# Will this change to a Trainium2 kernel pass its check?

The kernel runs 3 model parts in a row (switch, bloom560, glmedge) on the 8 cores of one Trainium2 chip. It is written with Tile and Bass and kept as a source tree under src/, which a build step joins into one file. The check builds it, runs it in the instruction-level simulator with the race detector on, and compares the outputs with a reference. The source before the change passes.

## The change

~~~diff
--- a/src/bloom560/load.py
+++ b/src/bloom560/load.py
@@ -1,10 +1,11 @@
 def load_qkv(k):
-    st, a, ins = k.stream, k.a, k.ins
+    st, a, got = k.stream, k.a, []
     for i, name in enumerate("qkv"):
-        w = ins[f"bloom560_w_{name}"]
-        st.load(a.wraw2, a.wraw2[:, i, :, :], w[0:768, :].rearrange("(p k) c -> p k c", p=128))
-        st.load(a.wext2, a.wext2[0:42, i, :, :], w[768:1020, :].rearrange("(p k) c -> p k c", p=42))
-        st.load(a.wext2, a.wext2[42:43, i, 0:4, :], w[1020:1024, :].rearrange("(p k) c -> p k c", p=1))
+        w = k.ins[f"bloom560_w_{name}"]
+        got.append(st.load(a.wraw2, a.wraw2[:, i, :, :], w[0:768, :].rearrange("(p k) c -> p k c", p=128)))
+        got.append(st.load(a.wext2, a.wext2[0:42, i, :, :], w[768:1020, :].rearrange("(p k) c -> p k c", p=42)))
+        got.append(st.load(a.wext2, a.wext2[42:43, i, 0:4, :], w[1020:1024, :].rearrange("(p k) c -> p k c", p=1)))
+    return got
 def load_out_projection(k):
     w = k.ins["bloom560_w_o"][:, :].rearrange("(k p) c -> p k c", p=128)
     for h in range(2):
--- a/src/bloom560/prepare.py
+++ b/src/bloom560/prepare.py
@@ -2,6 +2,7 @@
 from src.common import columns
 from src.common.arena import BF
 from src.common.kernel import ACTF, ALU
+from src.common.stream import landed
 def zero(k):
     a, g = k.a, k.nc.gpsimd
     return k.pool(g.memset(a.wext2[:, :, 4:6, :], 0.0))
@@ -11,7 +12,7 @@
     v.memset(a.qa2[64:128, :], 0.0)
     v.memset(a.qb2[0:64, :], 0.0)
     k.dve(v.memset(a.v2[:, :, :, 64:65], 1.0))
-def alongside(k):
+def alongside(k, loaded):
     a, g, v, s, pool, dve, act = k.a, k.nc.gpsimd, k.nc.vector, k.nc.scalar, k.pool, k.dve, k.act
     ints = a.alibi2[:, 1, :].bitcast(a.counti.dtype)
     pool.wait(v, pool(g.iota(ints, pattern=[[1, 1024]], base=-896, channel_multiplier=-1)))
@@ -24,6 +25,10 @@
         out = a.alibi2[:, h, :]
         last = g.affine_select(out=out, in_=out, pattern=[[-1, 1024]], compare_op=ALU.is_ge, fill=-BIG, base=896, channel_multiplier=1)
     pool(last)
+    for _ in range(4):
+        yield
+    for engine in (s, v):
+        landed(engine, *loaded)
     scaled = None
     for t in range(KIN + 1):
         if scaled is not None:
--- a/src/bloom560/sections.py
+++ b/src/bloom560/sections.py
@@ -37,9 +37,9 @@
         prepare.pad(k)
         warm(k, 3, 10)
         rest(k, "z2t")
-        load.load_up(k, (2, 3))
+        load.load_up(k, (1, 2, 3))
         load.load_row_biases(k)
-        load.load_down(k, range(4))
+        load.load_down(k, (0, 1))
         attention.attention(k)
 def project(k):
     nc = k.nc
@@ -51,6 +51,7 @@
     ):
         touch(k, pe="wo2 wu2_0 wu2_1 wu2_2 wu2_3 wd2_0 wd2_1", act="hid2", dve="z3 h3t")
         rest(k, "mix2")
+        load.load_down(k, (2, 3))
         glm_load.load_gate_up(k)
         outproj.begin(k)
         warm(k, 2, 4)
--- a/src/switch/sections.py
+++ b/src/switch/sections.py
@@ -91,8 +91,6 @@
         act="ps zeros junk_s rr h1",
         dve="ps gown mown rank sel pos16 selg gall mall sums mine owner split nrow nrowb cnt row16 val compact count comb expand h1 rr colv ba2 bx2",
     ):
-        rest(k, "mix1b")
-        bloom_load.load_qkv(k)
         masked = route.masks(k)
         outproj.begin(k)
         touch(k, pe="wo1", act="sent", dve="h1", bank=6, spare=5)
@@ -123,11 +121,12 @@
         warm(k, 6, 2)
         tail = k.pool(nc.gpsimd.memset(a.hid1[:, :, experts.SLOTS :], 0.0))
         rest(k, "sent")
+        got_qkv = bloom_load.load_qkv(k)
         got_down = load.load_expert(k, "down")
         bloom_load.load_out_projection(k)
-        bloom_load.load_up(k, (0, 1))
+        bloom_load.load_up(k, (0,))
         ready = experts.compaction(k)
-        aside = chain(prepare.alongside(k), route.overflow(k))
+        aside = chain(prepare.alongside(k, got_qkv), route.overflow(k))
         hid = experts.gate_up(k, ready, aside)
         for _ in aside:
             pass
~~~

## Review

The diff moves load_qkv from before route.masks to after rest(k, "sent"), and passes its handles to prepare.alongside. Which lines of src/ define or use landed, rest, touch, wraw2, wext2, alongside and the load calls that the diff names?

~~~text
$ grep -rnE 'def landed|landed\(|def rest|def touch|wraw2|wext2|alongside|load_qkv|load_up\(|load_down\(|mix1b|prepare\.zero' src
src/bloom560/sections.py:15:        pe="ps comb back_in ident z2 zeros vrows vquads wraw2 ba2 wext2 bx2",
src/bloom560/sections.py:40:        load.load_up(k, (2, 3))
src/bloom560/sections.py:42:        load.load_down(k, range(4))
src/bloom560/sections.py:59:        glm_load.load_down(k)
src/bloom560/plan.py:6:    **stack(WQ2, ("wraw2", [3, 6, 128], BF), ("wqkv2", [6, 3, 128], BF), end=A0),
src/bloom560/plan.py:7:    **stack(WU2 + 16_384, ("wext2", [3, 6, 128], BF), end=WU2 + 21_504),
src/bloom560/prepare.py:7:    return k.pool(g.memset(a.wext2[:, :, 4:6, :], 0.0))
src/bloom560/prepare.py:14:def alongside(k):
src/bloom560/prepare.py:32:            dve(v.scalar_tensor_tensor(out, a.wext2[0:43, :, t - 1, :], columns.ext(a, "bloom560_g_a", t - 1), out, op0=ALU.mult, op1=ALU.add))
src/bloom560/prepare.py:34:            scaled = act(s.activation(a.wqkv2[:, t, :, :], a.wraw2[:, :, t, :], ACTF.Copy, scale=columns.six(a, "bloom560_g_a", t)))
src/bloom560/prepare.py:42:            nc.tensor.matmul(out, a.wraw2[:, m, t, :], a.ba2[:, t : t + 1], start=t == 0, stop=False)
src/bloom560/prepare.py:44:            last = nc.tensor.matmul(out, a.wext2[0:43, m, t, :], a.bx2[0:43, t : t + 1], start=False, stop=t == KIN - 1)
src/bloom560/load.py:1:def load_qkv(k):
src/bloom560/load.py:5:        st.load(a.wraw2, a.wraw2[:, i, :, :], w[0:768, :].rearrange("(p k) c -> p k c", p=128))
src/bloom560/load.py:6:        st.load(a.wext2, a.wext2[0:42, i, :, :], w[768:1020, :].rearrange("(p k) c -> p k c", p=42))
src/bloom560/load.py:7:        st.load(a.wext2, a.wext2[42:43, i, 0:4, :], w[1020:1024, :].rearrange("(p k) c -> p k c", p=1))
src/bloom560/load.py:12:def load_up(k, chunks):
src/bloom560/load.py:17:def load_down(k, chunks):
src/switch/sections.py:15:        act="ps x1all junk_s r1 colv h1t qf1 k1 v1 s1 negm1 p1 pt1 mix1b",
src/switch/sections.py:16:        dve="ps counti row16 colv x1all junk_v r1 h1t side k1 qf1 qa1 qb1 bias_a bias_b s1 negm1 pt1 rec1 nat1 mix1b",
src/switch/sections.py:17:        pool=constants.ALL + " w_raw six wext2 v1 got1a wo1",
src/switch/sections.py:73:        prepare.zero(k)
src/switch/sections.py:94:        rest(k, "mix1b")
src/switch/sections.py:95:        bloom_load.load_qkv(k)
src/switch/sections.py:118:        act="ps zeros colv hc relu1 eo back wraw2 wqkv2",
src/switch/sections.py:119:        dve="ps colv cnt ncmax flag hc relu1 hid1 eo back alibi2 wqkv2 wext2",
src/switch/sections.py:128:        bloom_load.load_up(k, (0, 1))
src/switch/sections.py:130:        aside = chain(prepare.alongside(k), route.overflow(k))
src/switch/plan.py:16:    **stack(A0 + 22_016, ("mix1b", [8, 64], BF)),
src/switch/attention.py:50:        return spread(a.mix1a[0:64, :, 64 * g : 64 * g + 64] if g < 2 else a.mix1b[64:128, :, :], i, n, turned)
src/schedule.py:14:        exchange(k, [(a.got1a[0:64], a.mix1a[0:64]), (a.got1b[64:128], a.mix1b[64:128])], rearrange=HEADS)
src/common/warm.py:6:def touch(k, pe="", act="", dve="", bank=7, spare=6):
src/common/stream.py:25:def landed(engine, *tickets):
src/common/stream.py:28:def rest(k, name):
src/glmedge/load.py:8:def load_down(k):
~~~

The grep showed landed and rest in src/common/stream.py, touch in src/common/warm.py, and load_qkv at src/switch/sections.py:95. Open hazards: the act and dve lists at lines 118-119, which name wraw2 and wext2, the dropped rest, wd2 and wu2 memory, queue order, semaphore counts. What order do sections and loads have here?

~~~text
$ cat -n src/switch/sections.py | sed -n '62,141p'
62	        x.rstd(2)
63	        x.rstd(3)
64	        for i in range(4, 8):
65	            x.scale(i)
66	            if i % 2:
67	                x.turn(i // 2)
68	        k.dve.wait(nc.gpsimd, k.dve.n)
69	        ones = k.pool(nc.gpsimd.memset(a.v1[:, :, :, 64:65], 1.0))
70	        late = constants.build(k)
71	        k.pool.wait(nc.gpsimd, k.pool(nc.gpsimd.memset(a.got1a[:], 0.0)))
72	        k.pool.wait(nc.gpsimd, k.pool(nc.gpsimd.memset(a.wo1[64:128, 4:8, :], 0.0)))
73	        prepare.zero(k)
74	        keys = [qkv.keys(k, 0, first_k, on_act=True)]
75	        queries = qkv.queries(k, 0, first_q, on_act=True)
76	        for b in range(3):
77	            x.out(1, b)
78	        second_k = qkv.project(k, qkv.K, 1, x)
79	        k.pool.wait(nc.vector, first)
80	        own = qkv.own(k, 0, queries)
81	        keys.append(qkv.keys(k, 1, second_k, on_act=True))
82	        for ticket in got_b:
83	            nc.vector.wait_ge(*ticket)
84	        k.pool.wait(nc.tensor, got_w[qkv.V])
85	        attention.Attention(k, x, ones, {0: [*keys, (k.dve, own)]}, late).run()
86	def dispatch(k):
87	    a = k.a
88	    with section(
89	        k, "switch_dispatch",
90	        pe="ps ident selg compact xo got1a got1b wo1 sel h1 zeros below mown owner mine ones split blocks nrowb six eight sloperow",
91	        act="ps zeros junk_s rr h1",
92	        dve="ps gown mown rank sel pos16 selg gall mall sums mine owner split nrow nrowb cnt row16 val compact count comb expand h1 rr colv ba2 bx2",
93	    ):
94	        rest(k, "mix1b")
95	        bloom_load.load_qkv(k)
96	        masked = route.masks(k)
97	        outproj.begin(k)
98	        touch(k, pe="wo1", act="sent", dve="h1", bank=6, spare=5)
99	        counted = route.count(k, masked)
100	        outproj.project_own(k, 0)
101	        route.sender(k, counted)
102	        outproj.project_own(k, 1)
103	        route.gated(k)
104	        ready = route.receiver(k)
105	        outproj.select(k, outproj.project_shared(k))
106	        finished(k, k.act, "sent")
107	        finished(k, k.dve, "sent")
108	        warm(k, 6, 2)
109	        rows = columns.turn_rest(k, a.bank(7)[:, 420:])
110	        route.turn(k, ready)
111	        columns.copy_rest(k, a.bank(7)[:, 420:], rows)
112	        warm(k, 6, 6)
113	def expert(k):
114	    nc, a = k.nc, k.a
115	    with section(
116	        k, "switch_experts",
117	        pe="ps sent_in compact hc w_e_gate w_e_up hid1 w_e_down expand eo zeros",
118	        act="ps zeros colv hc relu1 eo back wraw2 wqkv2",
119	        dve="ps colv cnt ncmax flag hc relu1 hid1 eo back alibi2 wqkv2 wext2",
120	        pool="hid1 alibi2",
121	    ):
122	        touch(k, pe="compact", act="hc relu1", dve="hid1", spare=5)
123	        warm(k, 6, 2)
124	        tail = k.pool(nc.gpsimd.memset(a.hid1[:, :, experts.SLOTS :], 0.0))
125	        rest(k, "sent")
126	        got_down = load.load_expert(k, "down")
127	        bloom_load.load_out_projection(k)
128	        bloom_load.load_up(k, (0, 1))
129	        ready = experts.compaction(k)
130	        aside = chain(prepare.alongside(k), route.overflow(k))
131	        hid = experts.gate_up(k, ready, aside)
132	        for _ in aside:
133	            pass
134	        experts.expand(k, hid, experts.down(k, hid, tail, got_down))
135	        warm(k, 2, 4)
~~~

Lines 94-95 and 125-128 show the old and new load positions; the section lists name wraw2 under act and wext2 under dve. What do rest, landed and load in src/common/stream.py wait on and increment?

~~~text
$ cat -n src/common/stream.py | sed -n '1,60p'
1	RING = 12
2	class Stream:
3	    def __init__(self, tc):
4	        self.queue = tc.nc.sync
5	        self.ring = [tc.alloc_semaphore(f"load{i}") for i in range(RING)]
6	        self.next, self.counts, self.done = 0, [0] * RING, {}
7	    def reset(self):
8	        self.counts, self.done = [0] * RING, {}
9	    def load(self, tensor, out, in_):
10	        i = self.next
11	        self.next = (i + 1) % RING
12	        sem = self.ring[i]
13	        if self.counts[i]:
14	            self.queue.wait_ge(sem, self.counts[i])
15	        self.queue.dma_start(out=out, in_=in_).then_inc(sem, 16)
16	        self.counts[i] += 16
17	        self.done.setdefault((sem, self.counts[i]), []).append(tensor[:])
18	        return sem, self.counts[i]
19	def bunch(k, loads):
20	    for _, out, in_ in loads:
21	        k.nc.scalar.dma_start(out=out, in_=in_).then_inc(k.bunch, 16)
22	    ticket = k.bunch, 16 * len(loads)
23	    k.stream.done.setdefault(ticket, []).extend(tensor[:] for tensor, _, _ in loads)
24	    return ticket
25	def landed(engine, *tickets):
26	    for sem, count in tickets:
27	        engine.wait_ge(sem, count)
28	def rest(k, name):
29	    k.stream.load(getattr(k.a, name), k.a.first_column(name)[64:65, :], k.ins["bloom560_b_o"][0:1].unsqueeze(0))
~~~

From the alongside and zero matches of the first grep: which engines read wraw2 and wext2 in src/bloom560/prepare.py, in what order, and where do the four yields and the landed waits of the diff fall?

~~~text
$ cat -n src/bloom560/prepare.py | sed -n '1,56p'
1	from src.bloom560.config import BIG, KIN
2	from src.common import columns
3	from src.common.arena import BF
4	from src.common.kernel import ACTF, ALU
5	def zero(k):
6	    a, g = k.a, k.nc.gpsimd
7	    return k.pool(g.memset(a.wext2[:, :, 4:6, :], 0.0))
8	def pad(k):
9	    a, v = k.a, k.nc.vector
10	    k.act.wait(v, k.act.n)
11	    v.memset(a.qa2[64:128, :], 0.0)
12	    v.memset(a.qb2[0:64, :], 0.0)
13	    k.dve(v.memset(a.v2[:, :, :, 64:65], 1.0))
14	def alongside(k):
15	    a, g, v, s, pool, dve, act = k.a, k.nc.gpsimd, k.nc.vector, k.nc.scalar, k.pool, k.dve, k.act
16	    ints = a.alibi2[:, 1, :].bitcast(a.counti.dtype)
17	    pool.wait(v, pool(g.iota(ints, pattern=[[1, 1024]], base=-896, channel_multiplier=-1)))
18	    dve.wait(v, dve(v.tensor_scalar_mul(a.alibi2[:, 0, :], ints, columns.slope(a, 0))))
19	    yield
20	    scaled = dve(v.tensor_scalar_mul(a.alibi2[:, 1, :], ints, columns.slope(a, 1)))
21	    yield
22	    dve.wait(g, scaled)
23	    for h in range(2):
24	        out = a.alibi2[:, h, :]
25	        last = g.affine_select(out=out, in_=out, pattern=[[-1, 1024]], compare_op=ALU.is_ge, fill=-BIG, base=896, channel_multiplier=1)
26	    pool(last)
27	    scaled = None
28	    for t in range(KIN + 1):
29	        if scaled is not None:
30	            act.wait(v, scaled)
31	            out = a.wqkv2[0:43, t - 1, :, :]
32	            dve(v.scalar_tensor_tensor(out, a.wext2[0:43, :, t - 1, :], columns.ext(a, "bloom560_g_a", t - 1), out, op0=ALU.mult, op1=ALU.add))
33	        if t < KIN:
34	            scaled = act(s.activation(a.wqkv2[:, t, :, :], a.wraw2[:, :, t, :], ACTF.Copy, scale=columns.six(a, "bloom560_g_a", t)))
35	        yield
36	def bias_sums(k):
37	    nc, a = k.nc, k.a
38	    columns.turn(k, a.bank(7))
39	    for m in range(3):
40	        out = a.bank(5)[:, m : m + 1]
41	        for t in range(KIN):
42	            nc.tensor.matmul(out, a.wraw2[:, m, t, :], a.ba2[:, t : t + 1], start=t == 0, stop=False)
43	        for t in range(KIN):
44	            last = nc.tensor.matmul(out, a.wext2[0:43, m, t, :], a.bx2[0:43, t : t + 1], start=False, stop=t == KIN - 1)
45	    return k.pe(last)
46	def biases(k, summed):
47	    a, v, dve = k.a, k.nc.vector, k.dve
48	    k.pe.wait(v, summed)
49	    dve.wait(v, dve(v.tensor_copy(a.cols[:], a.bank(7).bitcast(BF)[:, 0 : columns.NT])))
50	    at = columns.AT["bloom560_b_q"]
51	    dve.wait(v, dve(v.tensor_tensor(a.bias2[:, 0:3], a.bank(5)[:, 0:3], a.cols[:, at : at + 3], op=ALU.add)))
52	    dve(v.tensor_scalar(a.bias2[:, 3:4], a.bias2[:, 0:1], 0.125, None, op0=ALU.mult))
~~~

In stream.py, load serialises by ring slot on the sync queue and records a done ticket; rest is a small load into a named tensor. prepare.py line 32 reads wext2 on vector and line 34 reads wraw2 on scalar, without a load wait there. Who consumes first_column, finished and chain?

~~~text
$ grep -rnE '\.done|def section|first_column|def finished|def chain|finished\(|chain\(|class Order|overflow\(|load_row_biases|stream\.reset|clear|landed|WQ2\b|WU2\b' src
src/bloom560/sections.py:25:        finished(k, k.dve, "z2t")
src/bloom560/sections.py:41:        load.load_row_biases(k)
src/bloom560/sections.py:61:        finished(k, k.act, "h3t")
src/bloom560/sections.py:62:        finished(k, k.dve, "h3t")
src/bloom560/sections.py:77:        finished(k, k.act, "ps", "hid2", "cols")
src/bloom560/sections.py:84:            finished(k, k.dve, f"pp_{half}")
src/bloom560/sections.py:86:                finished(k, k.dve, "ps")
src/bloom560/sections.py:103:        finished(k, k.act, "ps", "r3", "gate3")
src/bloom560/sections.py:104:        finished(k, k.dve, "ps", "junk3", "r3", "z4")
src/bloom560/sections.py:106:        finished(k, k.act, "w3u")
src/bloom560/plan.py:1:from src.common.arena import A0, BF, F32, W0, WO2, WQ2, WU2, stack
src/bloom560/plan.py:3:    **{f"wu2_{c}": (WU2 + at, [2, 2048], BF) for c, at in enumerate((0, 8192, 24_576, 32_768))},
src/bloom560/plan.py:4:    **{f"wd2_{c}": (at, [4, 1024], BF) for c, at in enumerate((WU2 + 40_960, WU2 + 49_152, W0, W0 + 8192))},
src/bloom560/plan.py:6:    **stack(WQ2, ("wraw2", [3, 6, 128], BF), ("wqkv2", [6, 3, 128], BF), end=A0),
src/bloom560/plan.py:7:    **stack(WU2 + 16_384, ("wext2", [3, 6, 128], BF), end=WU2 + 21_504),
src/bloom560/plan.py:9:    **stack(W0 + 57_344, ("alibi2", [2, 1024], F32), end=WU2),
src/bloom560/load.py:22:def load_row_biases(k):
src/switch/experts.py:11:            last = chain(nc, outs[t], ((a.sent_in[:, h, t::KT], a.compact[:, h, 0:SLOTS]) for h in range(2)))
src/switch/experts.py:32:            chain(nc, out[:, 0:SLOTS], ((a.w_e_gate[:, t, cols], a.hc[:, t, :]) for t in range(KT)))
src/switch/experts.py:36:        tick = pe(chain(nc, out[:, 256 : 256 + SLOTS], ((a.w_e_up[:, t, cols], a.hc[:, t, :]) for t in range(KT))))
src/switch/experts.py:71:            last = chain(nc, out, ((a.expand[:, s, h, :], a.eo[:, s, lo:hi]) for s in range(2)))
src/switch/fallback.py:22:        chain(nc, out[:, 128 * i : 128 * i + 128], ((a.fw[:, i, t, :], a.ft[:, t, :]) for t in range(KT)))
src/switch/sections.py:7:from src.common.stream import landed, rest
src/switch/sections.py:106:        finished(k, k.act, "sent")
src/switch/sections.py:107:        finished(k, k.dve, "sent")
src/switch/sections.py:130:        aside = chain(prepare.alongside(k), route.overflow(k))
src/switch/route.py:56:def overflow(k):
src/switch/plan.py:1:from src.common.arena import A0, BF, F32, I32, W0, WU2, stack
src/switch/plan.py:4:N0 = WU2 + 37_376
src/switch/plan.py:6:    **stack(E0, ("w_e_gate", [6, 1536], BF), ("w_e_up", [6, 1536], BF), ("w_e_down", [12, 768], BF), end=WU2),
src/switch/plan.py:8:    **stack(N0 + 11_520, ("wo1", [8, 768], BF), end=WU2 + 65_536),
src/switch/plan.py:9:    **stack(WU2 + 28_672, ("xo", [768], BF)),
src/switch/plan.py:10:    **stack(WU2 + 30_720, ("bias_a", [1920], BF), ("bias_b", [1408], BF), end=N0),
src/switch/plan.py:13:    **stack(WU2 + 24_576, ("pt1", [2, 1024], BF)),
src/switch/plan.py:23:    **stack(WU2 + 21_504, ("junk_v", [768], BF), ("junk_s", [768], BF)),
src/switch/plan.py:40:    WU2 + 61_184,
src/switch/plan.py:46:    ("rank", [8], F32), ("val", [2, 2], F32), ("nrow", [2], F32), ("nrowb", [2], BF), ("cnt", [64], F32), ("selg", [2, 128], BF), ("ncmax", [12], F32), ("flag", [2], I32), end=WU2 + 65_536,
src/switch/attention.py:39:            finished(k, k.act, "mix1a")
src/switch/attention.py:40:            finished(k, k.dve, "mix1a")
src/common/warm.py:7:    nc, column = k.nc, k.a.first_column
(62 lines in all)
~~~

The plan lines 3-7 place wu2_1 at WU2+8192, wd2_2 and wd2_3 at W0 and W0+8192, and wext2 at WU2+16384; the long list hid the definitions of done and section. Which lines of src/common define section, finished and first_column and consume the done tickets?

~~~text
$ grep -rnE 'def (section|finished|first_column|chain|stack|touch|warm|wait|__call__)|\.done|clear|stream\.reset|release|add_dep|W0 =|WQ2|WU2|A0 =|E0' src/common
src/common/warm.py:2:def warm(k, bank, n):
src/common/warm.py:6:def touch(k, pe="", act="", dve="", bank=7, spare=6):
src/common/arena.py:5:W0 = 0
src/common/arena.py:6:WU2, WO2, WQ2 = 65_536, 131_072, 147_456
src/common/arena.py:7:A0 = 158_208
src/common/arena.py:26:    def first_column(self, name):
src/common/arena.py:34:def stack(base, *items, end=BYTES):
src/common/stream.py:6:        self.next, self.counts, self.done = 0, [0] * RING, {}
src/common/stream.py:8:        self.counts, self.done = [0] * RING, {}
src/common/stream.py:17:        self.done.setdefault((sem, self.counts[i]), []).append(tensor[:])
src/common/stream.py:23:    k.stream.done.setdefault(ticket, []).extend(tensor[:] for tensor, _, _ in loads)
src/common/order.py:6:    def __call__(self, ins, by=1):
src/common/order.py:10:    def wait(self, engine, tick):
src/common/order.py:16:def finished(k, counter, *names):
src/common/order.py:19:def section(k, name, **uses):
src/common/order.py:23:    k.stream.reset()
src/common/order.py:31:        for key, tensors in (*k.early.items(), *k.stream.done.items()):
src/common/softmax.py:20:    def wait(self, engine, *key):
src/common/kernel.py:23:def chain(nc, out, pairs):
~~~

That grep put section and finished at src/common/order.py:16-31, which reset the stream and walk the done tickets. In which order does the section reset the counts and hand on those tickets?

~~~text
$ cat -n src/common/order.py | sed -n '1,60p'
1	from contextlib import contextmanager
2	class Counter:
3	    def __init__(self, tc, name, engine):
4	        self.sem, self.engine, self.n = tc.alloc_semaphore(name), engine, 0
5	        self.seen = {}
6	    def __call__(self, ins, by=1):
7	        ins.then_inc(self.sem, by)
8	        self.n += by
9	        return self.n
10	    def wait(self, engine, tick):
11	        if tick > self.seen.get(engine, 0):
12	            engine.wait_ge(self.sem, tick)
13	            self.seen[engine] = tick
14	    def reset(self):
15	        self.n, self.seen = 0, {}
16	def finished(k, counter, *names):
17	    k.early.setdefault((counter.sem, counter.n), []).extend(getattr(k.a, x)[:] for x in names)
18	@contextmanager
19	def section(k, name, **uses):
20	    counters = dict(pe=k.pe, act=k.act, dve=k.dve, pool=k.pool)
21	    for c in counters.values():
22	        c.reset()
23	    k.stream.reset()
24	    k.early, done = {}, {}
25	    with k.tc.tile_critical(name=name, done=done):
26	        yield
27	        for which, names in uses.items():
28	            c = counters[which]
29	            assert c.n, (name, which)
30	            done.setdefault((c.sem, c.n), []).extend(getattr(k.a, x)[:] for x in names.split())
31	        for key, tensors in (*k.early.items(), *k.stream.done.items()):
32	            done.setdefault(key, []).extend(tensors)
~~~

order.py shows that a section resets every counter and the ring counts, and hands tile_critical the done tickets of its loads. The diff moves wd2_2 and wd2_3 into the section after attention and wu2_1 into the attention one. Which section of src/bloom560/sections.py reads them?

~~~text
$ cat -n src/bloom560/sections.py | sed -n '8,87p'
8	from src.glmedge import front as glm_front
9	from src.glmedge import load as glm_load
10	from src.glmedge import mlp as glm_mlp
11	from src.switch import combine
12	def begin(k):
13	    with section(
14	        k, "bloom_norm",
15	        pe="ps comb back_in ident z2 zeros vrows vquads wraw2 ba2 wext2 bx2",
16	        act="ps zeros y0b mv2 z2t",
17	        dve="ps y0b st2 mv2 z2 cols bias2",
18	    ):
19	        touch(k, pe="comb", act="z2t", dve="y0b z2")
20	        k.act.wait(k.nc.scalar, k.act(k.nc.scalar.activation(k.a.y0b[:, 767:768], k.a.zeros[:, 0:1], ACTF.Copy)))
21	        warm(k, 4, 2)
22	        ticks = combine.combine(k)
23	        summed = prepare.bias_sums(k)
24	        front.norm(k, *ticks)
25	        finished(k, k.dve, "z2t")
26	        prepare.biases(k, summed)
27	def attend(k):
28	    with section(
29	        k, "bloom_attention",
30	        pe="ps ident wqkv2 zall2_0 zall2_1 vt2 qa2 qb2 k2 p2 pt2 v2 nat2 zeros",
31	        act="ps zeros bias2 qa2 vt2 v2 s2 negm2 p2 pt2 mix2",
32	        dve="ps bias2 qa2 qb2 k2 v2 alibi2 negm2 s2 pt2 rec2 nat2 mix2",
33	        pool="strip3",
34	    ):
35	        glm_front.constants(k)
36	        touch(k, pe="wqkv2", act="qa2 vt2 v2 p2", dve="k2 qb2 s2 mix2")
37	        prepare.pad(k)
38	        warm(k, 3, 10)
39	        rest(k, "z2t")
40	        load.load_up(k, (2, 3))
41	        load.load_row_biases(k)
42	        load.load_down(k, range(4))
43	        attention.attention(k)
44	def project(k):
45	    nc = k.nc
46	    with section(
47	        k, "bloom_outproj",
48	        pe="ps zeros ones brow2 ident y0b got2 wo2 z3 hid2 wu2_0 wu2_1 wu2_2 wu2_3 wd2_0 wd2_1",
49	        act="ps zeros mv2 shift2 z3 colv hid2 cols",
50	        dve="ps st2 mv2 shift2 z3 colv own3 strip3",
51	    ):
52	        touch(k, pe="wo2 wu2_0 wu2_1 wu2_2 wu2_3 wd2_0 wd2_1", act="hid2", dve="z3 h3t")
53	        rest(k, "mix2")
54	        glm_load.load_gate_up(k)
55	        outproj.begin(k)
56	        warm(k, 2, 4)
57	        ticks = outproj.project(k)
58	        k.pe.wait(nc.sync, ticks[-1])
59	        glm_load.load_down(k)
60	        ready = outproj.norm(k, ticks)
61	        finished(k, k.act, "h3t")
62	        finished(k, k.dve, "h3t")
63	        glm_front.own_rows(k)
64	        gelu = mlp.up(k, 0, ready)
65	        for lo, _ in outproj.HALVES:
66	            outproj.row_bias(k, 1, lo)
67	        mlp.down(k, 0, 0, range(8), gelu)
68	def neighbour(k):
69	    nc = k.nc
70	    with section(
71	        k, "bloom_neighbour",
72	        pe="ps h3p hid2 wu2_0 wu2_1 wu2_2 wu2_3 wd2_0 wd2_1 wd2_2 wd2_3",
73	        act="colv w3g",
74	        dve="colv w3g",
75	    ):
76	        gelu = mlp.up(k, 1)
77	        finished(k, k.act, "ps", "hid2", "cols")
78	        nc.scalar.preload_act_table_set(LN_EXP)
79	        gate = glm_mlp.Fold(k, k.a.w3g)
80	        gate.multiply()
81	        gate.add(range(2))
82	        for half, tiles in enumerate((range(2, 5), range(5, 8))):
83	            mlp.round_partial(k, half, mlp.down(k, 1, half, range(FT), gelu, start=True, stop=True))
84	            finished(k, k.dve, f"pp_{half}")
85	            if half:
86	                finished(k, k.dve, "ps")
87	            gate.add(tiles)
~~~

Lines 67 and 72 show mlp.down over range(8) in bloom_outproj, whose pe list stops at wd2_1, and wd2_2 and wd2_3 listed for bloom_neighbour. From sections.py:131, how does src/switch/experts.py step aside, and does any wait there depend on where scalar and vector would stall in landed?

~~~text
$ cat -n src/switch/experts.py | sed -n '1,64p'
1	from src.common.columns import six
2	from src.common.kernel import ACTF, ALU, chain
3	from src.switch.config import FT, KT, SLOTS
4	from src.switch.outproj import WIDE
5	def compaction(k):
6	    nc, a, pe = k.nc, k.a, k.pe
7	    ticks = []
8	    for bank, tiles in ((2, (0, 1)), (3, (2, 3)), (4, (4,)), (7, (5,))):
9	        outs = {t: a.bank(bank)[:, 256 * (t % 2) : 256 * (t % 2) + SLOTS] for t in tiles}
10	        for t in tiles:
11	            last = chain(nc, outs[t], ((a.sent_in[:, h, t::KT], a.compact[:, h, 0:SLOTS]) for h in range(2)))
12	        on_act = bank in (2, 4)
13	        eng, c = (nc.scalar, k.act) if on_act else (nc.vector, k.dve)
14	        pe.wait(eng, pe(last))
15	        for t in tiles:
16	            scale = six(a, "switch_g_m", t)
17	            ins = nc.scalar.activation(a.hc[:, t, :], outs[t], ACTF.Copy, scale=scale) if on_act else nc.vector.tensor_scalar_mul(a.hc[:, t, :], outs[t], scale)
18	            ticks.append((c, c(ins)))
19	    return ticks
20	def gate_up(k, ready, aside):
21	    nc, a, pe, dve, v, s = k.nc, k.a, k.pe, k.dve, k.nc.vector, k.nc.scalar
22	    ticks = []
23	    def arriving():
24	        for t, (c, tick) in enumerate(ready):
25	            c.wait(nc.tensor, tick)
26	            yield a.w_e_gate[:, t, 0::FT], a.hc[:, t, :]
27	    for m in range(FT):
28	        out, cols = a.bank((6, 5, 4, 7)[m % 4]), slice(m, None, FT)
29	        if m >= 4:
30	            dve.wait(nc.tensor, ticks[m - 4])
31	        if m:
32	            chain(nc, out[:, 0:SLOTS], ((a.w_e_gate[:, t, cols], a.hc[:, t, :]) for t in range(KT)))
33	        else:
34	            for t, (w, x) in enumerate(arriving()):
35	                nc.tensor.matmul(out[:, 0:SLOTS], w, x, start=t == 0, stop=t == KT - 1)
36	        tick = pe(chain(nc, out[:, 256 : 256 + SLOTS], ((a.w_e_up[:, t, cols], a.hc[:, t, :]) for t in range(KT))))
37	        pe.wait(s, tick)
38	        if m >= 2:
39	            dve.wait(s, ticks[m - 2])
40	        k.act.wait(v, k.act(s.activation(a.relu1[:, m % 2, :], out[:, 0:SLOTS], ACTF.Relu)))
41	        ticks.append(dve(v.tensor_tensor(a.hid1[:, m, 0:SLOTS], a.relu1[:, m % 2, :], out[:, 256 : 256 + SLOTS], op=ALU.mult)))
42	        next(aside, None)
43	    return ticks
44	def down(k, hid, zeros, got):
45	    nc, a, pe = k.nc, k.a, k.pe
46	    k.pool.wait(nc.tensor, zeros)
47	    done = []
48	    for (lo, hi), low, high in zip(WIDE, (2, 3), (4, 7)):
49	        first, second = a.bank(low)[:, 0 : hi - lo], a.bank(high)[:, 0 : hi - lo]
50	        for m in range(FT):
51	            k.dve.wait(nc.tensor, hid[m])
52	            if lo == 0 and m % 4 == 0:
53	                nc.tensor.wait_ge(*got[m // 4])
54	            last = nc.tensor.matmul(first, a.hid1[:, m, 0:128], a.w_e_down[:, m, lo:hi], start=m == 0, stop=m == FT - 1)
55	        pe.wait(nc.scalar, pe(last))
56	        done.append((k.act, k.act(nc.scalar.copy(a.eo[:, 0, lo:hi], first))))
57	        for m in range(FT):
58	            part = second[64 * (m % 2) : 64 * (m % 2) + 64, :]
59	            last = nc.tensor.matmul(part, a.hid1[:, m, 128:192], a.w_e_down[:, m, lo:hi], start=m < 2, stop=m >= FT - 2)
60	        pe.wait(nc.vector, pe(last))
61	        done.append((k.dve, k.dve(nc.vector.tensor_copy(a.eo[:, 1, lo:hi], second))))
62	    return done
63	def expand(k, hid, done):
64	    nc, a, pe, dve = k.nc, k.a, k.pe, k.dve
~~~

experts.py steps aside once per m of FT at line 42; got at line 53 is indexed by m // 4 on pe. Open hazards: whether tile_critical orders zero's memset before the later wext2 load, and the reuse of ring semaphores. Which library or docs lines define both?

~~~text
$ grep -rnE 'tile_critical|[Ss]emaphore race|race detector|wait_ge.*(race|order|exact|monoton)|SemaphoreRace|sem.*race' docs
(library or docs, not printed)
~~~

The docs grep pointed to docs/trainium-docs/programming-models/02-tile.md lines 118-140, on critical sections. At a section's entry with done given, what waits and for what?

~~~text
$ cat -n docs/trainium-docs/programming-models/02-tile.md | sed -n '114,166p'
(library or docs, not printed)
~~~

By 02-tile.md, an instruction in the body of a section with done= waits for what came before the section on its tensors (line 153), while Tile puts no waits among the instructions of the body (line 118). Open: whether mlp.down over range(8) touches wd2_2 or wd2_3, how many loads share the ring beside landed, and what overflow runs. Which lines decide the first of these?

~~~text
$ grep -rnE 'wd2_|wu2_|landed|st\.load\(|stream\.load\(|def load_|for (h|c|i|m|at|lo|part|chunk)\b.* in .*chunks|w_e_down|KIN =|^FT =|def down|def overflow|range\(3\).*load' src
src/bloom560/sections.py:48:        pe="ps zeros ones brow2 ident y0b got2 wo2 z3 hid2 wu2_0 wu2_1 wu2_2 wu2_3 wd2_0 wd2_1",
src/bloom560/sections.py:52:        touch(k, pe="wo2 wu2_0 wu2_1 wu2_2 wu2_3 wd2_0 wd2_1", act="hid2", dve="z3 h3t")
src/bloom560/sections.py:72:        pe="ps h3p hid2 wu2_0 wu2_1 wu2_2 wu2_3 wd2_0 wd2_1 wd2_2 wd2_3",
src/bloom560/sections.py:92:        pe="ps zeros ident hid2 pr_0 pr_1 wd2_0 wd2_1 wd2_2 wd2_3",
src/bloom560/mlp.py:18:            w = getattr(a, f"wu2_{t // 2}")
src/bloom560/mlp.py:25:def down(k, side, half, tiles, ticks=None, start=False, stop=False):
src/bloom560/mlp.py:31:        w = getattr(a, f"wd2_{m // 4}")
src/bloom560/plan.py:3:    **{f"wu2_{c}": (WU2 + at, [2, 2048], BF) for c, at in enumerate((0, 8192, 24_576, 32_768))},
src/bloom560/plan.py:4:    **{f"wd2_{c}": (at, [4, 1024], BF) for c, at in enumerate((WU2 + 40_960, WU2 + 49_152, W0, W0 + 8192))},
src/bloom560/load.py:1:def load_qkv(k):
src/bloom560/load.py:5:        st.load(a.wraw2, a.wraw2[:, i, :, :], w[0:768, :].rearrange("(p k) c -> p k c", p=128))
src/bloom560/load.py:6:        st.load(a.wext2, a.wext2[0:42, i, :, :], w[768:1020, :].rearrange("(p k) c -> p k c", p=42))
src/bloom560/load.py:7:        st.load(a.wext2, a.wext2[42:43, i, 0:4, :], w[1020:1024, :].rearrange("(p k) c -> p k c", p=1))
src/bloom560/load.py:8:def load_out_projection(k):
src/bloom560/load.py:11:        k.stream.load(k.a.wo2, k.a.wo2[:, 4 * h : 4 * h + 4, :], w[:, 4 * h : 4 * h + 4, :])
src/bloom560/load.py:12:def load_up(k, chunks):
src/bloom560/load.py:14:    for c in chunks:
src/bloom560/load.py:15:        tile = getattr(k.a, f"wu2_{c}")
src/bloom560/load.py:16:        k.stream.load(tile, tile[:], w[c, :, :, :])
src/bloom560/load.py:17:def load_down(k, chunks):
src/bloom560/load.py:19:    for c in chunks:
src/bloom560/load.py:20:        tile = getattr(k.a, f"wd2_{c}")
src/bloom560/load.py:21:        k.stream.load(tile, tile[:], w[c, :, :, :])
src/bloom560/load.py:22:def load_row_biases(k):
src/bloom560/load.py:24:        k.stream.load(k.a.brow2, k.a.brow2[0:1, i, :], k.ins[f"bloom560_{name}"][:].unsqueeze(0))
src/switch/experts.py:44:def down(k, hid, zeros, got):
src/switch/experts.py:54:            last = nc.tensor.matmul(first, a.hid1[:, m, 0:128], a.w_e_down[:, m, lo:hi], start=m == 0, stop=m == FT - 1)
src/switch/experts.py:59:            last = nc.tensor.matmul(part, a.hid1[:, m, 128:192], a.w_e_down[:, m, lo:hi], start=m < 2, stop=m >= FT - 2)
src/switch/config.py:3:FT = F // 128
src/switch/sections.py:7:from src.common.stream import landed, rest
src/switch/sections.py:117:        pe="ps sent_in compact hc w_e_gate w_e_up hid1 w_e_down expand eo zeros",
src/switch/route.py:5:def load_gates(k):
src/switch/route.py:7:    st.load(a.gall, a.gall[:], g[:, :].rearrange("(p i) c -> p i c", i=8))
src/switch/route.py:8:    st.load(a.gown, a.gown[:], src(g, k.pid_sp * 256, (2048, 4), (8, 32), (1, 8)))
src/switch/route.py:56:def overflow(k):
src/switch/front.py:8:def load_x(k, first, n):
src/switch/front.py:11:    return dict.fromkeys(range(first, first + n), k.stream.load(k.a.x1all, k.a.x1all[:, first : first + n, :], x[:, i : i + n, :]))
src/switch/plan.py:6:    **stack(E0, ("w_e_gate", [6, 1536], BF), ("w_e_up", [6, 1536], BF), ("w_e_down", [12, 768], BF), end=WU2),
src/switch/load.py:4:def load_bias(k):
src/switch/load.py:7:        st.load(a.bias_a, a.bias_a[:], src(pb, k.half_sp * (2 * 2047), (1, 128), (1, 1920))),
(66 lines in all)
~~~

The last grep showed mlp.py:31 picking wd2 by m // 4, so range(8) stays in wd2_0 and wd2_1; it did not show the load count of load_expert or the body of overflow. Remaining question for the check: does the changed kernel build and pass with the landed waits in alongside?

## Verdict

1. The change moves the q, k, v loads into switch_experts, the section whose alongside reads wraw2 on scalar (prepare.py:34) and wext2 on vector (prepare.py:32).
2. Before, they lay in switch_dispatch, and Tile ordered the readers by the load tickets that order.py:31-32 lists. Inside one body Tile adds no such wait. Now landed makes scalar and vector wait for all nine returned tickets before their first read. This is the heaviest risk, and it closes.
3. The memset of wext2 (prepare.py:7) lies in an earlier section and is listed under pool (switch/sections.py:17), so Tile orders the later load after it.
4. Ring: stream.py:13-14 makes the queue wait for the previous count before a slot is reused, so a later load cannot stand in for the first 16.
5. Stall: the stream's waits inside the section are on its own loads. Scalar and vector stop after m = 6 work (experts.py:42), and the loads were queued earlier, so no cycle appears.
6. wd2_2 and wd2_3: mlp.py:31 uses m // 4, so range(8) in bloom_outproj (line 67) reads wd2_0 and wd2_1; the other two are listed in bloom_neighbour. wu2_1 is loaded in bloom_attention, before the section that lists it.
7. Placement: the addresses are unchanged and the moved loads start later. Open: overflow, now stepped four yields later, was not read; it is drained before down (lines 132-134), so trouble is unlikely.

Forecast: passes.

## The check

~~~text
tile_stack_switch_bloom560_glmedge.py: 40 modules, 1853 lines
Relative error of output 0 in the simulator: 4.141e-03
Relative error of output 1 in the simulator: 6.897e-03
Relative error of output 2 in the simulator: 8.034e-03
1 passed
~~~

## What the pass rests on

The check passed, with relative errors of 4.141e-03, 6.897e-03 and 8.034e-03, so the landed waits suffice in that run. Scalar reads wraw2 in the same section as its loads. Does the kernel fail when scalar alone loses that wait while vector keeps it?

The landed wait of scalar in alongside guards the activations that read wraw2 (prepare.py, the line with ACTF.Copy and g_a). The loads are in the same tile_critical body, where Tile adds no order, and scalar has no other printed wait on the nine tickets. Vector keeps its own wait, so wext2 stays guarded. Without the scalar wait, the first activations read wraw2 with no printed wait ordering them after the sync queue's DMA writes; the race detector should report that pair, even if the four yields happen to let the data arrive in time.

~~~diff
--- a/src/bloom560/prepare.py
+++ b/src/bloom560/prepare.py
@@ -27,7 +27,7 @@
     pool(last)
     for _ in range(4):
         yield
-    for engine in (s, v):
+    for engine in (v,):
         landed(engine, *loaded)
     scaled = None
     for t in range(KIN + 1):
~~~

Likely a data race: RaceCondition between the sync-queue DMA write of wraw2 and the scalar activation that reads it in switch_experts; if the read comes early, an uninitialized or conflicting read of wraw2 should be reported instead.

~~~text
tile_stack_switch_bloom560_glmedge.py: 40 modules, 1853 lines
E   concourse.bass_interp.WorkerRaceCondition: Worker process crashed during simulation: 1 (exit code 1), 2 (exit code 1), 3 (exit code 1), 4 (exit code 1), 5 (exit code 1), 6 (exit code 1), 7 (exit code 1), 8 (exit code 1)
E   Worker 1 raised bass_rust.RaceCondition: Single-core race (core 0)
E   READ(timed_kernel/wraw2_188) without proper synchronization with prior op WRITE(timed_kernel/wraw2_188) that updates load6 to 48, but this READ only waited on load6 >= 32. The prior op is SDMA packets on HWDGE queue of SP (qSPDynamicHW) engines 0,1,2,3,4,5,6,7,8,9,10,11,12,13,14,15 (#30 on engine 0).
E   Prior Instruction I-1254 :  SP DMACopy wait:S[load6]>=32 out=[dt.bfloat16@timed_kernel/wraw2_188_set:[[2304, 128], [1, 768]]] in=[dt.bfloat16@bloom560_w_q_set:[[768, 128], [1, 768]]] queue=qSPDynamicHW mode=Copy oob_is_err=True cce_op=AluOpType.bypass single_packet=False ant_dge_precooked=True  update:S[load6]+=16 layer=timed_kernel
E   Current Instruction I-1442 : ACT Activation out=[dt.bfloat16@timed_kernel/wqkv2_189_set:[[2304, 128], [1, 384]]] in=[dt.bfloat16@timed_kernel/wraw2_188_set:[[2304, 128], [768, 3], [1, 128]], 0, dt.float32@timed_kernel/colv_219_set:[[70, 128], [1, 1]], 0] func=ActivationFunctionType.Copy  update:S[act]++1 layer=timed_kernel
E   Prior WRITE AP: PhysicalAccessPattern(ap=[[2304, 128], [1, 768]], offset=0, dtype=dt.bfloat16, dynamic_ap_info=None, memref='timed_kernel/wraw2_188', memsetref='timed_kernel/wraw2_188_set', shape_register=None, bass_ap=None)
E   Current READ AP: PhysicalAccessPattern(ap=[[2304, 128], [768, 3], [1, 128]], offset=0, dtype=dt.bfloat16, dynamic_ap_info=None, memref='timed_kernel/wraw2_188', memsetref='timed_kernel/wraw2_188_set', shape_register=None, bass_ap=None)
E   Shadow view of prior WRITE:673
E   Shadow view of current READ:802
E   Prior Instruction Traceback:
E     File "test_sim_stack_switch_bloom560_glmedge.py", line 1161, in test_tile_stack_switch_bloom560_glmedge
E       _rtest()
E     File "test_sim_stack_switch_bloom560_glmedge.py", line 867, in test_tile_stack_switch_bloom560_glmedge
E       _ret = tile_stack_switch_bloom560_glmedge_kernel(tc, ins, outs)
E     File "src/main.py:32, in tile_stack_switch_bloom560_glmedge_kernel
E       schedule__run(k)
E     File "src/schedule.py:17, in schedule__run
E       switch_sections__expert(k)
E     File "src/switch/sections.py:124, in switch_sections__expert
E       got_qkv = bloom560_load__load_qkv(k)
E     File "src/bloom560/load.py:5, in bloom560_load__load_qkv
E       got.append(st.load(a.wraw2, a.wraw2[:, i, :, :], w[0:768, :].rearrange("(p k) c -> p k c", p=128)))
E     File "src/common/stream.py:15, in load
E       self.queue.dma_start(out=out, in_=in_).then_inc(sem, 16)
E   Current Instruction Traceback:
E     File "test_sim_stack_switch_bloom560_glmedge.py", line 1161, in test_tile_stack_switch_bloom560_glmedge
E       _rtest()
E     File "test_sim_stack_switch_bloom560_glmedge.py", line 867, in test_tile_stack_switch_bloom560_glmedge
E       _ret = tile_stack_switch_bloom560_glmedge_kernel(tc, ins, outs)
E     File "src/main.py:32, in tile_stack_switch_bloom560_glmedge_kernel
E       schedule__run(k)
E     File "src/schedule.py:17, in schedule__run
E       switch_sections__expert(k)
E     File "src/switch/sections.py:130, in switch_sections__expert
E       hid = switch_experts__gate_up(k, ready, aside)
E     File "src/switch/experts.py:42, in switch_experts__gate_up
E       next(aside, None)
E     File "src/bloom560/prepare.py:39, in bloom560_prepare__alongside
E       scaled = act(s.activation(a.wqkv2[:, t, :, :], a.wraw2[:, :, t, :], common_kernel__ACTF.Copy, scale=common_columns__six(a, "bloom560_g_a", t)))
E   caused by RuntimeError: in instruction I-1442: OpDebugInfo(OpDebugInfoData { op_name: None, tensorizer_id: None, filename: Some("tile_stack_switch_bloom560_glmedge.py"), lineno: Some(856), bass_funcname: Some("bloom560_prepare__alongside"), kernel_name: Some("test_tile_stack_switch_bloom560_glmedge:timed_kernel"), 
E   (The other workers' errors are in this exception's `raised`, and on stderr.)
1 failed
~~~

## Why

The change puts the q, k and v loads into switch_experts, the section in which prepare.alongside reads wraw2 on scalar. By 02-tile.md, Tile inserts no waits between the instructions of one tile_critical body. load_qkv returns nine tickets, and landed makes scalar wait for them before its first activation that reads wraw2. The changed kernel passed; with scalar's landed wait alone removed, the race detector raised RaceCondition: the SP queue's DMA write of wraw2 updates load6 to 48, while the activation's read had waited only for load6 >= 32. No run isolates vector's wait, the four yields or the moved wu2 and wd2 loads.

Scalar's read of wraw2 held with the loads in an earlier section whose done lists their tickets, and with the loads in its own section behind scalar's landed wait; it failed there without that wait.

Read before the verdict: src/switch/sections.py:62-141, src/common/stream.py:1-60, src/bloom560/prepare.py:1-56, src/common/order.py:1-60, src/bloom560/sections.py:8-87, src/switch/experts.py:1-64, docs/trainium-docs/programming-models/02-tile.md:114-166.
